# Will this change to a Trainium2 kernel pass its check?

The kernel runs 3 model parts in a row (sana, mpt1b, qwenmoe) on the 8 cores of one Trainium2 chip. It is written with Tile and Bass and kept as a source tree under src/, which a build step joins into one file. The check builds it, runs it in the instruction-level simulator with the race detector on, and compares the outputs with a reference. The source before the change passes.

## The change

~~~diff
--- a/src/common/arena.py
+++ b/src/common/arena.py
@@ -27,7 +27,7 @@
         for other, a, b, f, l in self.placed:
             assert hi <= a or b <= lo or last < f or l < first, f"{name} and {other} share bytes"
         self.placed.append((name, lo, hi, first, last))
-        self.made.append((self.nc.alloc_sbuf_tensor_at(name, list(shape), dtype, offset=self.base + lo), last))
+        self.made.append((self.nc.alloc_sbuf_tensor_at(name, list(shape), dtype, offset=self.base + lo), first, last))
         return self.made[-1][0]
 class Shelf:
     def __init__(self, arena, region, offset=0):
--- a/src/common/banks.py
+++ b/src/common/banks.py
@@ -4,6 +4,7 @@
     def __init__(self, nc, es, i):
         self.t = es.enter_context(nc.psum_tensor(f"bank{i}", [128, 512], F32))
         self.free = ()
+        self.used = False
     @property
     def f32(self):
         return self.t[:]
@@ -17,5 +18,6 @@
         bank = self.banks[self.i % len(self.banks)]
         self.i += 1
         wait(pe, *bank.free)
+        bank.used = True
         return bank
 
--- a/src/common/consts.py
+++ b/src/common/consts.py
@@ -7,7 +7,7 @@
     def __init__(self, e, shelf):
         nc, pool, dve = e.nc, e.pool, e.dve
         self.identf = shelf.put("identf", [P, P], F32, 0, 6)
-        self.ident = shelf.put("ident", [P, P], BF, 0, 6)
+        self.ident = shelf.put("ident", [P, P], BF, 0, 7)
         self.ones = shelf.put("ones", [P, P], BF, 0, 6)
         self.blocks = shelf.put("blocks", [P, P], F32, 0, 1)
         self.eps = shelf.put("eps", [P, 2], F32, 0, 6)
--- a/src/common/env.py
+++ b/src/common/env.py
@@ -15,6 +15,9 @@
         self.wide = Ring(banks[4:8])
         self.stream = Stream(tc)
         self.exchange = Exchange(tc)
-    def tensors(self, phase):
-        return [t[:] for t, last in self.arena.made if last >= phase] + [b.t[:] for b in self.banks]
+    def begin(self):
+        for bank in self.banks:
+            bank.used = False
+    def tensors(self, first, last):
+        return [t[:] for t, a, b in self.arena.made if a <= last and b >= first] + [b.t[:] for b in self.banks if b.used]
 
--- a/src/mpt1b/order.py
+++ b/src/mpt1b/order.py
@@ -4,7 +4,6 @@
     e, c, m = k.e, k.c, k.m
     Gm = prepare.make_G(e, m, k.more, "mpt1b_g_m", [m.G_read])
     down = lambda *pieces: [prepare.load_down(e, m, k.ins, i, [*k.free_sana, e.pe.at()]) for i in pieces]
-    keys = lambda *pieces: [qprep.load_keys(e, k.q, k.ins, i, [e.pe.at()]) for i in pieces]
     down(0, 1)
     QK, T, S, X, here, M, C, x2 = {}, {}, {}, {}, {}, {}, {}, {}
     def scored(t):
@@ -16,11 +15,11 @@
     for t in range(3):
         M[t] = columns.merged(e, c, m, t, x[t])
         QK[t] = qkv.queries_keys(e, c, m, t, x[t], k.gw_qkv, M[t], [lambda: scored(t - 1)] if t else [])
-        down(2 * t + 2) if t < 2 else keys(0)
+        down(2 * t + 2)
         qkv.values(e, m, t, M[t], [lambda: mixed(t - 1)] if t else [])
-        down(2 * t + 3) if t < 2 else keys(1)
+        down(2 * t + 3) if t < 2 else None
     scored(2)
-    down(6, 7)
+    down(7)
     gw = prepare.fold(e, m, "up", [Gm])
     def residual(t, *calls):
         y = attend.residual(e, m, t, k.p.y0[:, t + 1, 0:256], here[t], calls)
@@ -29,24 +28,25 @@
     residual(0)
     mixed(2)
     residual(1, lambda: send(0))
-    keys(2)
     residual(2, lambda: send(1))
-    keys(3)
     send(2)
     return x2, gw
 def first_tile(k, x2, gw):
     e, c, m, q = k.e, k.c, k.m, k.q
-    qprep.load_query(e, q, k.ins, [e.pe.at()])
+    for i in range(4):
+        qprep.load_keys(e, q, k.ins, i, [e.pe.at()])
+    qprep.load_query(e, q, k.ins, [])
     k.M = [columns.merged(e, c, m, 3, x2[0])]
-    k.H = {0: mlp.hidden(e, c, m, 0, x2[0], gw, k.M[0])}
+    H = mlp.hidden(e, c, m, 0, x2[0], gw, k.M[0])
     k.y0.send(k.p.y0_all, k.p.y0[:], [k.y0_made, x2[2]])
     qprep.load_weights(e, q, k.ins, [e.pe.at()])
     e.nc.scalar.preload_act_table_set(k.ROOTS)
     k.M += [columns.merged(e, c, m, 3 + t, x2[t]) for t in (1, 2)]
-    k.part = mlp.parts(e, m, 0, mlp.turned(e, c, m, 0, k.H[0]))
+    k.part = mlp.parts(e, m, 0, mlp.turned(e, c, m, 0, H))
+    k.H = [mlp.hidden(e, c, m, 1, x2[1], gw, k.M[1])]
     k.y0.finish()
 def last(k, t, here):
     y = mlp.summed(k.e, k.c, k.m, t, here)
-    k.y1.send(k.m.y1_all[t][:], k.m.y1[:, t, :], [y])
+    k.y1[t // 2].send(k.m.y1_all[t][:], k.m.y1[:, t, :], [y])
     return y
 
--- a/src/mpt1b/plan.py
+++ b/src/mpt1b/plan.py
@@ -6,40 +6,39 @@
         a, self.mine = e.arena, mine
         self.w_qkv = a.place("mw_qkv", "M", 0, [P, KT, 3 * COLS], BF, 0, 3)
         self.w_o = a.place("mw_o", "M", 24576, [P, KT, COLS], BF, 0, 3)
-        self.w_up = a.place("mw_up", "D", 0, [P, KT, HIDDEN], BF, 1, 5)
+        self.w_up = a.place("mw_up", "D", 20736, [P, KT, HIDDEN], BF, 1, 5)
         self.w_down = a.place("mw_down", "E", 0, [P, HT, D], BF, 3, 6)
         self.xT = [a.place(f"mxT{t}", "XT", 4608 * (5 + t), [P, KT, P], BF, 3, 3) for t in range(TILES)]
-        self.x2T = [a.place(f"mx2T{t}", "XT", 4608 * (5 + t), [P, KT, P], BF, 4, 5 if t else 4) for t in range(TILES)]
+        self.x2T = [a.place(f"mx2T{t}", "XT", 4608 * (5 + t), [P, KT, P], BF, 4, 4 + t // 2) for t in range(TILES)]
         self.mixT = [a.place(f"mmixT{t}", "XT", 4608 * (1 + t), [P, KT, P], BF, 3, 3) for t in range(TILES)]
-        self.got = [a.place(f"mgot{t}", "XT", 4608 * (1 + t), [P, 8, COLS], BF, 4, 6 if t else 5) for t in range(TILES)]
-        self.y1_all = [a.place(f"y1_all{t}", "XT", 4608 * i, [P, 8, COLS], BF, 6 if t else 5, 6) for t, i in enumerate((5, 1, 7))]
+        self.got = [a.place(f"mgot{t}", "XT", 4608 * (1 + t), [P, 8, COLS], BF, 4, 5 + t) for t in range(TILES)]
+        self.y1_all = [a.place(f"y1_all{t}", "XT", 4608 * i, [P, 8, COLS], BF, 5 + t, 6 + t // 2) for t, i in enumerate((5, 1, 7))]
         self.part = [a.place(f"mpart{i}", "XT", 4608 * 4 * i, [P, D], BF, 4, 6) for i in range(2)]
-        s = Shelf(a, "D", 40960)
+        s, end = Shelf(a, "D", 8192), Shelf(a, "D", 53504)
         self.qkN = [s.put(f"mqkN{i}", [P, 2 * COLS], BF, 3, 3) for i in range(2)]
         self.vN = s.put("mvN", [P, TILES, COLS], BF, 3, 3)
         self.qkT = s.put("mqkT", [P, 4, T], BF, 3, 3)
         self.s = [s.put(f"ms{h}", [P, T], F32, 3, 3) for h in range(2)]
         self.p = [s.put(f"mp{h}", [P, T], BF, 3, 3) for h in range(2)]
-        self.pT = [s.put(f"mpT{h}", [P, T], BF, 3, 3) for h in range(2)]
-        self.bias = s.put("mbias", [P, 2, T], F32, 1, 3)
-        s = Shelf(a, "D", 40960)
+        self.bias = end.put("mbias", [P, 2, T], F32, 1, 3)
+        self.pT = [x.put(f"mpT{h}", [P, T], BF, 3, 3) for h, x in enumerate((s, end))]
+        self.gap, self.hide = (a.place(f"m{n}", "D", 8192 + at, [P, w], F32, 1, 1) for n, at, w in (("gap", 0, T), ("hide", 1536, P)))
+        s = Shelf(a, "D", 8192)
         self.hid = [s.put(f"mhid{i}", [P, HIDDEN], BF, 4, 6) for i in range(2)]
         self.hidT = [s.put(f"mhidT{i}", [P, HT, P], BF, 4, 6) for i in range(2)]
-        self.gap = a.place("mgap", "D", 40960, [P, T], F32, 1, 1)
-        self.hide = a.place("mhide", "D", 40960 + 1536, [P, P], F32, 1, 1)
         s = small
-        self.x2 = s.put("mx2", [P, TILES, COLS], F32, 3, 6)
-        self.y1 = s.put("my1", [P, TILES, COLS], BF, 5, 6)
+        self.x2 = s.put("mx2", [P, TILES, COLS], F32, 3, 7)
+        self.y1 = s.put("my1", [P, TILES, COLS], BF, 5, 7)
         self.xc = [s.put(f"mxc{i}", [P, COLS], BF, 2, 3) for i in range(2)]
         self.own = s.put("mown", [P, 2, COLS], BF, 0, 3)
         self.slope_bf = s.put("mslope_bf", [P, 2], BF, 0, 2)
         self.slope = s.put("mslope", [P, 4], F32, 0, 2)
         self.stat = [s.put(f"mstat{i}", [P, 8], F32, 2, 3) for i in range(2 * TILES)]
         self.stats = [s.put(f"mstats{i}", [P, 8, 8], F32, 2, 4) for i in range(2 * TILES)]
-        self.tmp = [s.put(f"mtmp{i}", [P, 8], F32, 2, 5 if i > TILES else 4) for i in range(2 * TILES)]
+        self.tmp = [s.put(f"mtmp{i}", [P, 8], F32, 2, 4 + i // 5) for i in range(2 * TILES)]
         self.red = [s.put(f"mred{h}", [P, 8], F32, 3, 3) for h in range(2)]
-        self.md = [s.put(f"mmd{i}", [P, P], BF, 0, 5 if i else 4) for i in range(TILES)]
-        self.rows = [s.put(f"mrows{i}", [P, P], BF, 2, 5 if i > TILES else 4) for i in range(2 * TILES)]
+        self.md = [s.put(f"mmd{i}", [P, P], BF, 0, 4 + i // 2) for i in range(TILES)]
+        self.rows = [s.put(f"mrows{i}", [P, P], BF, 2, 4 + i // 5) for i in range(2 * TILES)]
         self.G = s.put("mG", [P, 17, 32], BF, 0, 3)
         s = Shelf(a, "W", 24576)
         self.gw_qkv = s.put("mgw_qkv", [P, 3 * COLS], BF, 3, 3)
--- a/src/mpt1b/prepare.py
+++ b/src/mpt1b/prepare.py
@@ -12,9 +12,9 @@
     for i, n in enumerate("qkv"):
         e.stream.put(f"m_{n}", [rows_of(m.w_qkv[:, :, COLS * i:COLS * i + COLS], I[f"mpt1b_w_{n}"])])
     e.stream.put("m_o", [rows_of(m.w_o[:], I["mpt1b_w_o"])])
-def load_up(e, m, I, k, after):
-    m.up_loads.append(f"m_up{k}")
-    e.stream.put(m.up_loads[-1], [(m.w_up[:, i, :], I["mpt1b_w_up"][P * i:P * i + P, :]) for i in (2 * k, 2 * k + 1)], after)
+def load_up(e, m, I, first, last, after):
+    m.up_loads.append(f"m_up{first}")
+    e.stream.put(m.up_loads[-1], [(m.w_up[:, i, :], I["mpt1b_w_up"][P * i:P * i + P, :]) for i in range(first, last)], after)
 def load_down(e, m, I, k, after):
     m.down_loads.append(f"m_down{k}")
     e.stream.put(m.down_loads[-1], [(m.w_down[:, k, :], I["mpt1b_w_down"][P * k:P * k + P, :])], after)
--- a/src/qwenmoe/plan.py
+++ b/src/qwenmoe/plan.py
@@ -8,18 +8,19 @@
         self.w_q = a.place("qw_q", "W", 16384, [P, KT, COLS], BF, 4, 6)
         self.w_kv = a.place("qw_kv", "M", 0, [P, KT, 2, COLS], BF, 4, 6)
         self.vals = a.place("qvals", "M", 16384, [P, PAIRS, 2, P], BF, 5, 6)
-        self.w_o = a.place("qw_o", "D", 32768, [P, KT, COLS], BF, 1, 6)
+        self.w_o = a.place("qw_o", "D", 0, [P, KT, COLS], BF, 1, 6)
         s = Shelf(a, "W", 28160)
         self.b3 = s.put("qb3", [B, 3 * COLS], BF, 3, 6)
         self.cs = s.put("qcs", [B, 2, 64], BF, 3, 6)
-        s = Shelf(a, "D", 49152)
+        s = Shelf(a, "D", 16384)
         self.qkv = s.put("qqkv", [B, 3 * COLS], F32, 4, 6)
-        self.rot = s.put("qrot", [B, 4, 2, 64], F32, 4, 6)
-        self.sin = s.put("qsin", [B, 4, 2, 64], F32, 4, 6)
         self.mine = s.put("qmine", [P, 2, B], BF, 4, 6)
         self.xT = s.put("qxT", [P, KT, B], BF, 4, 6)
         self.mixT = s.put("qmixT", [P, KT, B], BF, 4, 6)
-        s = Shelf(a, "D")
+        s = Shelf(a, "D", 53504)
+        self.rot = s.put("qrot", [B, 4, 2, 64], F32, 4, 6)
+        self.sin = s.put("qsin", [B, 4, 2, 64], F32, 4, 6)
+        s = Shelf(a, "D", 20736)
         self.xg = s.put("qxg", [P, KT, B], BF, 6, 6)
         self.sq = s.put("qsq", [P, KT, B], BF, 6, 6)
         self.sc = s.put("qsc", [B, 2, S + 1], F32, 6, 6)
--- a/src/sana/loads.py
+++ b/src/sana/loads.py
@@ -12,20 +12,18 @@
 def matrix(dst, w, cols):
     rest = w[2048:2240, cols].rearrange("(p j) n -> j p n", j=2)
     return [(dst[:, 0:16, :], w[0:2048, cols].rearrange("(k p) n -> p k n", p=P)), *((dst[0:96, 16 + j, :], rest[j]) for j in range(2))]
-def split(dst, w, cuts):
-    return [x for cols, at, n in cuts.parts for x in matrix(dst[:, :, at:at + n], w, cols)]
-def mix_order(dst, w, cuts):
-    main, rest = [], []
-    for cols, at, n in cuts.parts:
-        d, v = dst[:, :, at:at + n], w[:, cols]
-        f = v[0:7 * HEADS, :].rearrange("(r f) n -> r f n", f=HEADS)
-        pairs = d[:, 0:14, :].rearrange("p (r j) n -> p r j n", j=2)
-        main += [(pairs[:, :, j, :], f[:, P * j:P * j + P, :].rearrange("r p n -> p r n")) for j in range(2)]
-        main += [(d[64:112, 14, :], v[2016:2064, :]), (d[112:128, 14, :], v[2064:2080, :]), (d[:, 15, :], v[2080:2208, :])]
-        for r in range(8):
-            first = HEADS * r + 256 if r < 7 else 2208
-            rest.append((d[16 * r:16 * r + 16, 16:18, :], v[first:first + 32, :].rearrange("(j p) n -> p j n", p=16)))
-    return main, rest
+def part(dst, w, cuts, i):
+    cols, at, n = cuts.parts[i]
+    return matrix(dst[:, :, at:at + n], w, cols)
+def mix_order(dst, w, cuts, i):
+    cols, at, n = cuts.parts[i]
+    d, v = dst[:, :, at:at + n], w[:, cols]
+    f = v[0:7 * HEADS, :].rearrange("(r f) n -> r f n", f=HEADS)
+    pairs = d[:, 0:14, :].rearrange("p (r j) n -> p r j n", j=2)
+    main = [(pairs[:, :, j, :], f[:, P * j:P * j + P, :].rearrange("r p n -> p r n")) for j in range(2)]
+    main += [(d[64:112, 14, :], v[2016:2064, :]), (d[112:128, 14, :], v[2064:2080, :]), (d[:, 15, :], v[2080:2208, :])]
+    first = [HEADS * r + 256 for r in range(7)] + [2208]
+    return main, [(d[16 * r:16 * r + 16, 16:18, :], v[x:x + 32, :].rearrange("(j p) n -> p j n", p=16)) for r, x in enumerate(first)]
 def row(dst, v, cuts):
     return [(dst[:, at:at + n], v[cols].unsqueeze(0).to_broadcast((dst.shape[0], n))) for cols, at, n in cuts.parts]
 def columns(dst, x, cuts):
--- a/src/sana/mlp.py
+++ b/src/sana/mlp.py
@@ -40,7 +40,7 @@
     return e.exchange.send(f"x2{t}", [stats, *spread(p, slot, p.xt[4 + t])], slot, [m, (e.dve, centred)])
 def fold_up(e, p, ready):
     nc = e.nc
-    e.stream.wait(nc.tensor, "s_mup")
+    e.stream.wait(nc.tensor, "s_mup", "s_mup_rest")
     wait(nc.tensor, *ready)
     bank = e.side.take(nc.tensor)
     out = bank.f32[:, 0:COLS]
@@ -73,7 +73,7 @@
     return e.exchange.send(f"hid{t}", spread(p, slot, p.xt[t]), slot, [m])
 def output(e, c, p, t, arrived, meanwhile=()):
     nc, v, src = e.nc, e.nc.vector, p.xt[t]
-    e.stream.wait(nc.tensor, "s_mdown")
+    e.stream.wait(nc.tensor, "s_mdown", "s_mdown_rest")
     wait(nc.tensor, arrived, p.one[t])
     bank = e.acc.take(nc.tensor)
     out = bank.f32[:, 0:COLS]
--- a/src/sana/order.py
+++ b/src/sana/order.py
@@ -15,7 +15,9 @@
     k.more.turn(e, c)
     G = prepare.make_G(e, p, k.more)
     ready(2), head("k", 2), head("v", 0), head("v", 1, lambda: ready(3))
+    mprep.load_up(e, m, k.ins, 0, 8, [(e.dve, N[3])])
     head("v", 2), head("k", 3), head("v", 3)
+    mprep.load_up(e, m, k.ins, 8, 16, [A["k", 3]])
     here = {}
     divided = lambda t: N.__setitem__(t, state.divided(e, p, t, [A["q", t], ksum]))
     turned = lambda t: qT.__setitem__(t, state.queries(e, c, p, t, N[t]))
@@ -37,19 +39,16 @@
     return here, lambda: mixed(3)
 def tail(k, here, mixed):
     e, c, p, m = k.e, k.c, k.p, k.m
-    up = lambda i: mprep.load_up(e, m, k.ins, i, [e.pe.at()])
     e.stream.wait(e.nc.vector, "s_xo", "m_own")
     C, x2, M, H, hid, x = {}, {}, {}, {}, {}, {}
     send = lambda t: x2.__setitem__(t, mlp.send_residual(e, c, p, t, C[t]))
     for t in range(4):
         C[t] = mlp.residual(e, c, p, t, here[t], [lambda: send(t - 1)] if t else [mixed])
-        up(t)
     k.alibi = mprep.alibi(e, m, k.phase0)
     M = {t: mlp.merged(e, c, p, t, x2[t]) for t in range(2)}
     sent = lambda t: hid.__setitem__(t, mlp.send_hidden(e, c, p, t, H[t]))
     for t in range(4):
         H[t] = mlp.hidden(e, c, p, t, x2[t], k.gw, M[t], [lambda: sent(t - 1)] if t else [lambda: send(3)])
-        up(4 + t)
         if t == 1:
             e.nc.scalar.preload_act_table_set(k.ROOTS)
             M |= {t: mlp.merged(e, c, p, t, x2[t]) for t in (2, 3)}
--- a/src/sana/plan.py
+++ b/src/sana/plan.py
@@ -4,9 +4,9 @@
 class Plan:
     def __init__(self, e, small):
         a = e.arena
-        self.w = {m: a.place(f"sw_{m}", "D", 10368 * i, [P, KT, HEADS], BF, 0, 0) for i, m in enumerate("kvq")}
-        self.x = a.place("sx", "D", 31104, [P, TILES, D], BF, 0, 0)
-        self.xn = [a.place(f"sxn{i}", "D", 49024 + 4480 * i, [P, D], BF, 0, 0) for i in range(2)]
+        self.w = {m: a.place(f"sw_{m}", "D", at, [P, KT, HEADS], BF, 0, 0) for m, at in (("q", 0), ("v", 10368), ("k", 47616))}
+        self.x = a.place("sx", "D", 20736, [P, TILES, D], BF, 0, 0)
+        self.xn = [a.place(f"sxn{i}", "D", 38656 + 4480 * i, [P, D], BF, 0, 0) for i in range(2)]
         self.w |= {m: a.place(f"sw_{m}", "W", 10080 * i, [P, KT, COLS], BF, 0, 2) for i, m in enumerate(("o", "mup", "mdown"))}
         self.xt = [a.place(f"xt{i}", "XT", 4608 * i, [P, KT, P], BF, 0, 2) for i in range(8)]
         s = Shelf(a, "E")
--- a/src/sana/prepare.py
+++ b/src/sana/prepare.py
@@ -1,6 +1,6 @@
 from src.common.consts import ALU
 from src.common.ticks import wait
-from src.sana.loads import Slices, columns, matrix, mix_order, row, split
+from src.sana.loads import Slices, columns, matrix, mix_order, part, row
 def first_loads(e, p, I, gains):
     nc, put = e.nc, e.stream.put
     cuts = e.cuts = Slices(nc, nc.sync)
@@ -11,18 +11,19 @@
     tile(0), gains.load(e, p.gain_rows, p.gain_ends, "sp"), tile(1), mat("k"), tile(2), mat("v"), tile(3), mat("q")
 def late_loads(e, p, I):
     zero = e.dve.mark(e.nc.vector.memset(p.w["o"][0:64, 14, :], 0.0))
-    main, _ = mix_order(p.w["o"], I["sana_w_o"], e.cuts)
-    e.stream.put("s_o", main, [(e.dve, zero)])
+    p.zero = e.dve, zero
+    e.stream.put("s_o", mix_order(p.w["o"], I["sana_w_o"], e.cuts, 0)[0], [p.zero])
     for m in ("mup", "mdown"):
-        bias = [(p.w[m][96:97, 16, at:at + n], I[f"sana_b_{m}"][cols].unsqueeze(0)) for cols, at, n in e.cuts.parts] if m == "mdown" else []
-        e.stream.put(f"s_{m}", split(p.w[m], I[f"sana_w_{m}"], e.cuts) + bias)
-def small_loads(e, p, I):
-    here = Slices(e.nc, e.nc.gpsimd)
-    put = lambda name, pairs: e.stream.put(name, pairs, queue="pool")
+        e.stream.put(f"s_{m}", part(p.w[m], I[f"sana_w_{m}"], e.cuts, 0))
+def small_loads(e, p, I, here):
+    put = lambda name, pairs, after=(): e.stream.put(name, pairs, after, queue="pool")
     put("s_b_out", [x for i, m in enumerate(("o", "mup")) for x in row(p.b_out[:, i, :], I[f"sana_b_{m}"], here)])
     put("s_xo", columns(p.xo, I["sana_x"], here) + row(p.gm[:], I["sana_g_m"], here))
-    put("s_o_rest", mix_order(p.w["o"], I["sana_w_o"], here)[1])
-    return here
+    (_, wide), (main, narrow) = (mix_order(p.w["o"], I["sana_w_o"], here, i) for i in range(2))
+    put("s_o_rest", main + wide + narrow, [p.zero])
+    put("s_mup_rest", part(p.w["mup"], I["sana_w_mup"], here, 1))
+    bias = [(p.w["mdown"][96:97, 16, at:at + n], I["sana_b_mdown"][cols].unsqueeze(0)) for cols, at, n in here.parts]
+    put("s_mdown_rest", part(p.w["mdown"], I["sana_w_mdown"], here, 1) + bias)
 def make_G(e, p, gains):
     g, pool = e.nc.gpsimd, e.pool
     g.memset(p.own[:], 1.0)
--- a/src/schedule.py
+++ b/src/schedule.py
@@ -9,6 +9,7 @@
 from src.qwenmoe import attend as qattend, order as qwenmoe, prepare as qprep, tokens
 from src.qwenmoe.plan import Plan as QwenPlan
 from src.sana import order as sana, prepare
+from src.sana.loads import Slices
 from src.sana.plan import Plan as SanaPlan
 FIRST = ("sana_g_a", "sana_b_a")
 MORE = ("sana_g_m", "sana_b_m", "mpt1b_g_a", "mpt1b_g_m", "qwenmoe_g_a")
@@ -17,7 +18,8 @@
     def __init__(self, tc, es, ins):
         self.ins, self.e = ins, Env(tc, es)
         self.shelf = Shelf(self.e.arena, "S")
-        self.y0, self.y1, self.y2 = Home(self.e, "y0"), Spread(self.e, "y1"), Spread(self.e, "y2")
+        self.y0, self.y2 = Home(self.e, "y0"), Spread(self.e, "y2")
+        self.y1 = [Spread(self.e, f"y1_{i}") for i in range(2)]
     def start(self):
         e, ins = self.e, self.ins
         e.nc.scalar.preload_act_table_set(self.ROOTS)
@@ -29,7 +31,9 @@
         prepare.first_loads(e, p, ins, self.gains)
         self.more.load(e, p.more_rows, p.more_ends, "pool")
         prepare.late_loads(e, p, ins)
-        mprep.small_loads(e, self.m, ins, prepare.small_loads(e, p, ins))
+        here = Slices(e.nc, e.nc.gpsimd)
+        mprep.small_loads(e, self.m, ins, here)
+        prepare.small_loads(e, p, ins, here)
         mprep.load_attention(e, self.m, ins)
         prepare.clear(e, p)
         mprep.start(e, self.m)
@@ -39,24 +43,23 @@
     def second(self):
         e, c, m, q = self.e, self.c, self.m, self.q
         qprep.load_values(e, q, self.ins, [])
-        H = [mmlp.hidden(e, c, m, 1, self.x2[1], self.gw, self.M[1])]
         self.keys = [qprep.turn_keys(e, c, q, i) for i in range(8)][6:]
         x = tokens.handed_over(e, c, q, m.y1, mpt1b.last(self, 0, self.part))
-        H.append(mmlp.hidden(e, c, m, 2, self.x2[2], self.gw, self.M[2]))
+        self.H.append(mmlp.hidden(e, c, m, 2, self.x2[2], self.gw, self.M[2]))
         self.read = [e.pe.at()]
         e.nc.scalar.preload_act_table_set(self.ROOTS)
-        s = qwenmoe.Steps(self, x)
+        s, h = qwenmoe.Steps(self, x), mmlp.turned(e, c, m, 1, self.H[0])
         s.project()
-        h = mmlp.turned(e, c, m, 1, H[0])
-        here = [mmlp.parts(e, m, 1, h, [[], [s.query], [s.score], [s.soften]])]
-        h = mmlp.turned(e, c, m, 2, H[1])
-        here.append(mmlp.parts(e, m, 2, h, [[], [s.weigh], [s.mix], []]))
-        mpt1b.last(self, 1, here[0])
-        y = qattend.output(e, c, q, s.here)
-        self.y2.send(q.y2_all[:], q.y2[:], [y])
-        mpt1b.last(self, 2, here[1])
-        self.y1.finish()
+        here = mmlp.parts(e, m, 1, h, [[], [s.query], [s.score], [s.soften]])
+        h = mmlp.turned(e, c, m, 2, self.H[1])
+        self.part = mmlp.parts(e, m, 2, h, [[], [s.weigh], [s.mix], []])
+        mpt1b.last(self, 1, here)
+        self.y2.send(q.y2_all[:], q.y2[:], [qattend.output(e, c, q, s.here)])
+        self.y1[0].finish()
         self.y2.finish()
+    def third(self):
+        mpt1b.last(self, 2, self.part)
+        self.y1[1].finish()
         self.e.exchange.finish()
     def end(self, sem):
         nc = self.e.nc
@@ -76,11 +79,18 @@
                 part = k.p.y0_all[:, r - 1] if r else k.p.y0[:]
                 nc.sync.dma_start(out=y0[:, :, 256 * r:256 * r + 256], in_=part[:, :, 0:256])
                 nc.sync.dma_start(out=y0[:, :, 2048 + 24 * r:2072 + 24 * r], in_=part[:, :, 256:280])
-        done, end = {}, tc.alloc_semaphore("end")
+        y1 = lambda t: nc.sync.dma_start(out=outs[1][128 * t:128 * t + 128, :].rearrange("p (r n) -> p r n", r=8), in_=k.m.y1_all[t][:])
+        done, end = {}, tc.alloc_semaphore("end2")
         with tc.tile_critical(name="second", done=done):
+            k.e.begin()
             k.second()
-            done[end, k.end(end)] = k.e.tensors(5)
-        for t in range(3):
-            nc.sync.dma_start(out=outs[1][128 * t:128 * t + 128, :].rearrange("p (r n) -> p r n", r=8), in_=k.m.y1_all[t][:])
+            done[end, k.end(end)] = k.e.tensors(5, 6)
+        y1(0), y1(1)
         nc.sync.dma_start(out=outs[2][:, :].rearrange("p (r n) -> p r n", r=8), in_=k.q.y2_all[:])
+        done, end = {}, tc.alloc_semaphore("end3")
+        with tc.tile_critical(name="third", done=done):
+            k.e.begin()
+            k.third()
+            done[end, k.end(end)] = k.e.tensors(7, 7)
+        y1(2)
 
~~~

## Review

The diff splits one tile_critical section in src/schedule.py into sections named second and third, replaces self.y1 by a list of two Spread objects and narrows the tensors handed to each done map. This look at src/schedule.py asks in which order the loads, sections and output copies stand before the change, and which tensors the earlier sections hand over.

~~~text
$ cat -n src/schedule.py | sed -n '14,90p'
14	MORE = ("sana_g_m", "sana_b_m", "mpt1b_g_a", "mpt1b_g_m", "qwenmoe_g_a")
15	class Stack:
16	    ROOTS = "natural_log_exp_and_others"
17	    def __init__(self, tc, es, ins):
18	        self.ins, self.e = ins, Env(tc, es)
19	        self.shelf = Shelf(self.e.arena, "S")
20	        self.y0, self.y1, self.y2 = Home(self.e, "y0"), Spread(self.e, "y1"), Spread(self.e, "y2")
21	    def start(self):
22	        e, ins = self.e, self.ins
23	        e.nc.scalar.preload_act_table_set(self.ROOTS)
24	        self.c = Consts(e, self.shelf)
25	        self.gains, self.more = (Gains(e, self.shelf, n, [(v, ins[v]) for v in vs], l) for n, vs, l in (("gains", FIRST, 0), ("more_gains", MORE, 6)))
26	        p = self.p = SanaPlan(e, self.shelf)
27	        self.m, self.q = MptPlan(e, self.shelf, p.mine), QwenPlan(e)
28	        self.q.ident16 = self.c.ident[0:16, 0:16]
29	        prepare.first_loads(e, p, ins, self.gains)
30	        self.more.load(e, p.more_rows, p.more_ends, "pool")
31	        prepare.late_loads(e, p, ins)
32	        mprep.small_loads(e, self.m, ins, prepare.small_loads(e, p, ins))
33	        mprep.load_attention(e, self.m, ins)
34	        prepare.clear(e, p)
35	        mprep.start(e, self.m)
36	    def first(self):
37	        self.x2, self.gw = mpt1b.attention(self, sana.tail(self, *sana.attention(self)))
38	        mpt1b.first_tile(self, self.x2, self.gw)
39	    def second(self):
40	        e, c, m, q = self.e, self.c, self.m, self.q
41	        qprep.load_values(e, q, self.ins, [])
42	        H = [mmlp.hidden(e, c, m, 1, self.x2[1], self.gw, self.M[1])]
43	        self.keys = [qprep.turn_keys(e, c, q, i) for i in range(8)][6:]
44	        x = tokens.handed_over(e, c, q, m.y1, mpt1b.last(self, 0, self.part))
45	        H.append(mmlp.hidden(e, c, m, 2, self.x2[2], self.gw, self.M[2]))
46	        self.read = [e.pe.at()]
47	        e.nc.scalar.preload_act_table_set(self.ROOTS)
48	        s = qwenmoe.Steps(self, x)
49	        s.project()
50	        h = mmlp.turned(e, c, m, 1, H[0])
51	        here = [mmlp.parts(e, m, 1, h, [[], [s.query], [s.score], [s.soften]])]
52	        h = mmlp.turned(e, c, m, 2, H[1])
53	        here.append(mmlp.parts(e, m, 2, h, [[], [s.weigh], [s.mix], []]))
54	        mpt1b.last(self, 1, here[0])
55	        y = qattend.output(e, c, q, s.here)
56	        self.y2.send(q.y2_all[:], q.y2[:], [y])
57	        mpt1b.last(self, 2, here[1])
58	        self.y1.finish()
59	        self.y2.finish()
60	        self.e.exchange.finish()
61	    def end(self, sem):
62	        nc = self.e.nc
63	        for engine in (nc.tensor, nc.scalar, nc.vector, nc.gpsimd, nc.sync):
64	            engine.drain().then_inc(sem, 1)
65	        return 5
66	def run(tc, ins, outs):
67	    nc = tc.nc
68	    with ExitStack() as es:
69	        k = Stack(tc, es, ins)
70	        with tc.tile_critical(name="first"):
71	            k.start()
72	            k.first()
73	        y0 = outs[0][:, :].rearrange("(t p) d -> p t d", p=128)
74	        with tc.If(nc.sync.partition_id() == 0):
75	            for r in range(8):
76	                part = k.p.y0_all[:, r - 1] if r else k.p.y0[:]
77	                nc.sync.dma_start(out=y0[:, :, 256 * r:256 * r + 256], in_=part[:, :, 0:256])
78	                nc.sync.dma_start(out=y0[:, :, 2048 + 24 * r:2072 + 24 * r], in_=part[:, :, 256:280])
79	        done, end = {}, tc.alloc_semaphore("end")
80	        with tc.tile_critical(name="second", done=done):
81	            k.second()
82	            done[end, k.end(end)] = k.e.tensors(5)
83	        for t in range(3):
84	            nc.sync.dma_start(out=outs[1][128 * t:128 * t + 128, :].rearrange("p (r n) -> p r n", r=8), in_=k.m.y1_all[t][:])
85	        nc.sync.dma_start(out=outs[2][:, :].rearrange("p (r n) -> p r n", r=8), in_=k.q.y2_all[:])
~~~

src/schedule.py lines 17 to 20 build y0, y1 and y2, lines 66 to 85 run sections first and second followed by four copies, and tensors(5) reaches done on line 82. This grep, following Spread, Exchange, Stream and end(sem) from the diff, asks where the semaphores are allocated, incremented, cleared and waited on in src/.

~~~text
$ grep -rnE 'class (Spread|Home|Exchange|Stream|Ring|Arena|Consts|Steps)|alloc_semaphore|then_inc|sem_clear|wait_ge|wait_op|\.sem\b|clear\(|barrier|def finish' src
src/qwenmoe/order.py:2:class Steps:
src/sana/prepare.py:46:def clear(e, p):
src/schedule.py:34:        prepare.clear(e, p)
src/schedule.py:64:            engine.drain().then_inc(sem, 1)
src/schedule.py:79:        done, end = {}, tc.alloc_semaphore("end")
src/common/outputs.py:8:class Home:
src/common/outputs.py:21:                    g.remote_dma(dst[rows, r - 1], src[rows], self.arrive.sem, self.sent.sem, peer.peer_pid, peer.peer_routing_id, few(peer.peer_dma_mask))
src/common/outputs.py:22:                g.sem_inc(self.arrive.sem, 7 * PIECES * ENGINES)
src/common/outputs.py:24:                g.sem_inc(self.sent.sem, PIECES * ENGINES)
src/common/outputs.py:27:    def finish(self):
src/common/outputs.py:29:class Spread:
src/common/outputs.py:36:        op = g.remote_dma_broadcast_einops(dst, src, remote_sem=self.arrive.sem, local_sem=self.sent.sem, repeat="R p n -> S p R n")
src/common/outputs.py:39:    def finish(self):
src/common/arena.py:14:class Arena:
src/common/banks.py:13:class Ring:
src/common/stream.py:6:        self.ring = [[tc.alloc_semaphore(f"{name}{i}"), 0] for i in range(depth)]
src/common/stream.py:11:            self.engine.wait_ge(*slot)
src/common/stream.py:13:class Stream:
src/common/stream.py:23:            q.engine.dma_start(out=out, in_=in_, max_dma_last_dim=piece).then_inc(slot[0], 16)
src/common/stream.py:28:            engine.wait_ge(*self.landed[name])
src/common/consts.py:6:class Consts:
src/common/exchange.py:2:class Exchange:
src/common/exchange.py:17:            op = self.g.remote_dma_broadcast_einops(dst, src, remote_sem=arrive.sem, local_sem=self.sent[slot].sem, **{how: pattern})
src/common/exchange.py:21:    def finish(self):
src/common/ticks.py:3:        self.sem, self.n = tc.alloc_semaphore(name, fresh=fresh), 0
src/common/ticks.py:5:        inst.then_inc(self.sem, by)
src/common/ticks.py:13:            engine.wait_ge(tick.sem, n)
~~~

The grep pointed to src/common/outputs.py lines 8 to 39 for Home and Spread, to ticks.py lines 3 to 13, stream.py lines 6 to 28 and exchange.py lines 2 to 21. This read of outputs.py asks what Spread waits on per send, what its finish waits on, whether it counts several sends, and what changes when y1 becomes two objects.

~~~text
$ cat -n src/common/outputs.py | sed -n '1,46p'
1	from concourse.replica_groups import get_cc_xor_peer_info
2	from src.common.ticks import Tick, wait
3	ENGINES, PIECES = 8, 4
4	def few(mask):
5	    bits = [i for i in range(16) if mask >> i & 1][:ENGINES]
6	    assert len(bits) == ENGINES
7	    return sum(1 << i for i in bits)
8	class Home:
9	    def __init__(self, e, name):
10	        self.e = e
11	        self.sent, self.arrive = Tick(e.tc, f"{name}_sent"), Tick(e.tc, f"{name}_here", fresh=True)
12	    def send(self, dst, src, ready):
13	        g = self.e.nc.gpsimd
14	        wait(g, *ready)
15	        for arm in g.switch_core_id(n=128):
16	            r = arm.logical % 8
17	            if r:
18	                peer = get_cc_xor_peer_info(arm.logical, r)
19	                for i in range(PIECES):
20	                    rows = slice(32 * ((i + r) % PIECES), 32 * ((i + r) % PIECES) + 32)
21	                    g.remote_dma(dst[rows, r - 1], src[rows], self.arrive.sem, self.sent.sem, peer.peer_pid, peer.peer_routing_id, few(peer.peer_dma_mask))
22	                g.sem_inc(self.arrive.sem, 7 * PIECES * ENGINES)
23	            else:
24	                g.sem_inc(self.sent.sem, PIECES * ENGINES)
25	        self.sent.n += PIECES * ENGINES
26	        self.arrive.n += 7 * PIECES * ENGINES
27	    def finish(self):
28	        wait(self.e.nc.gpsimd, self.arrive.at(), self.sent.at())
29	class Spread:
30	    def __init__(self, e, name):
31	        self.e = e
32	        self.sent, self.arrive = Tick(e.tc, f"{name}_sent"), Tick(e.tc, f"{name}_here", fresh=True)
33	    def send(self, dst, src, ready):
34	        g = self.e.nc.gpsimd
35	        wait(g, *ready)
36	        op = g.remote_dma_broadcast_einops(dst, src, remote_sem=self.arrive.sem, local_sem=self.sent.sem, repeat="R p n -> S p R n")
37	        self.arrive.n += op.ins.remote_sem_inc()
38	        self.sent.n += g.remote_dma_broadcast_local_sem_inc
39	    def finish(self):
40	        wait(self.e.nc.gpsimd, self.arrive.at(), self.sent.at())
~~~

outputs.py lines 29 to 40 answer: finish waits for all counted arrivals and sends, so y1[0] covers tiles 0 and 1 and y1[1] tile 2. Open hazards: mw_up bytes 20736 to 53504 of region D over sx, sxn and sw_k; gap, hide and qw_o over sw_q, bias over sw_k; bank lists; query and key loads. This look asks what N and A mark and what phase0 is.

~~~text
$ cat -n src/sana/order.py | sed -n '1,62p'
1	from src.mpt1b import columns, prepare as mprep
2	from src.qwenmoe import prepare as qprep
3	from src.sana import inputs, mix, mlp, prepare, qkv, state
4	def attention(k):
5	    e, c, p, m = k.e, k.c, k.p, k.m
6	    T, A, qT, N = {}, {}, {}, {}
7	    head = lambda n, t, *calls: A.__setitem__((n, t), qkv.head_columns(e, c, p, n, t, T[t], calls))
8	    normed = lambda t: N.__setitem__(t, inputs.normed(e, c, p, t))
9	    def ready(t):
10	        T[t] = inputs.turned(e, c, p, k.gains, t, N[t])
11	        if t < 2:
12	            normed(t + 2)
13	    normed(0), k.gains.turn(e, c), normed(1)
14	    ready(0), ready(1), head("k", 0), head("k", 1)
15	    k.more.turn(e, c)
16	    G = prepare.make_G(e, p, k.more)
17	    ready(2), head("k", 2), head("v", 0), head("v", 1, lambda: ready(3))
18	    head("v", 2), head("k", 3), head("v", 3)
19	    here = {}
20	    divided = lambda t: N.__setitem__(t, state.divided(e, p, t, [A["q", t], ksum]))
21	    turned = lambda t: qT.__setitem__(t, state.queries(e, c, p, t, N[t]))
22	    mixed = lambda t: here.__setitem__(t, mix.mixed(e, p, t, [bd, qT[t]]))
23	    head("q", 0)
24	    bd, ksum = state.states(e, c, p, [A["k", 3], A["v", 3]])
25	    divided(0)
26	    head("q", 1, lambda: turned(0))
27	    divided(1)
28	    head("q", 2, lambda: mixed(0), lambda: turned(1))
29	    divided(2)
30	    head("q", 3, lambda: mixed(1), lambda: turned(2))
31	    divided(3)
32	    k.phase0 = [e.pe.at()]
33	    e.stream.wait(e.nc.tensor, "s_b_out")
34	    mixed(2)
35	    k.gw = mlp.fold_up(e, p, [G])
36	    turned(3)
37	    return here, lambda: mixed(3)
38	def tail(k, here, mixed):
39	    e, c, p, m = k.e, k.c, k.p, k.m
40	    up = lambda i: mprep.load_up(e, m, k.ins, i, [e.pe.at()])
41	    e.stream.wait(e.nc.vector, "s_xo", "m_own")
42	    C, x2, M, H, hid, x = {}, {}, {}, {}, {}, {}
43	    send = lambda t: x2.__setitem__(t, mlp.send_residual(e, c, p, t, C[t]))
44	    for t in range(4):
45	        C[t] = mlp.residual(e, c, p, t, here[t], [lambda: send(t - 1)] if t else [mixed])
46	        up(t)
47	    k.alibi = mprep.alibi(e, m, k.phase0)
48	    M = {t: mlp.merged(e, c, p, t, x2[t]) for t in range(2)}
49	    sent = lambda t: hid.__setitem__(t, mlp.send_hidden(e, c, p, t, H[t]))
50	    for t in range(4):
51	        H[t] = mlp.hidden(e, c, p, t, x2[t], k.gw, M[t], [lambda: sent(t - 1)] if t else [lambda: send(3)])
52	        up(4 + t)
53	        if t == 1:
54	            e.nc.scalar.preload_act_table_set(k.ROOTS)
55	            M |= {t: mlp.merged(e, c, p, t, x2[t]) for t in (2, 3)}
56	    qprep.load_out(e, k.q, k.ins, k.phase0)
57	    Ga = mprep.make_G(e, m, k.more, "mpt1b_g_a", [])
58	    gone = lambda t: x.__setitem__(t, columns.send(e, c, m, t, m.xT[t], C[t]))
59	    for t in range(4):
60	        y = mlp.output(e, c, p, t, hid[t], [lambda: gone(t - 2)] if t > 1 else [lambda: sent(3)] if t == 0 else [])
61	        if t > 0:
62	            C[t - 1] = columns.centred(e, m, t - 1, p.y0[:, t, 0:256], y)
~~~

order.py lines 13 to 32 and 56 show phase0 as a PE tick after head q 3, handed to alibi (line 47) and load_out (line 56); N[t] is what inputs.normed returns, until divided puts its own mark there (line 20). This look at inputs.py, named on line 8, asks which engine reads sx and writes sxn last, what N[3] marks, and which engine reads sxn.

~~~text
$ cat -n src/sana/inputs.py | sed -n '1,50p'
1	from src.common.consts import ACT, ALU, P
2	from src.common.norm import roots
3	from src.common.ticks import wait
4	from src.sana.config import EPS_COL, KT, ROWS
5	def normed(e, c, p, t):
6	    nc, v, dve = e.nc, e.nc.vector, e.dve
7	    x, bn, tmp, xn = p.x[:, t, :], p.bn[t % 2], p.tmp[t], p.xn[t % 2]
8	    e.stream.wait(v, f"x{t}")
9	    for i in range(5):
10	        m = dve.mark(v.bn_stats(out=bn[:, i, :], in_=x[:, 448 * i:448 * i + 448]))
11	    wait(v, (dve, m))
12	    got = dve.mark(v.bn_aggr(out=tmp[:, 0:2], in_=bn[:].rearrange("p i s -> p (i s)")))
13	    wait(nc.scalar, (dve, got))
14	    root = roots(e, tmp[:, 1:2], c.eps[:, EPS_COL:EPS_COL + 1], tmp[:, 2:3], tmp[:, 3:4])
15	    wait(v, (e.act, root), p.xn_free[t % 2])
16	    return dve.mark(v.tensor_scalar(out=xn[:], in0=x, scalar1=tmp[:, 0:1], scalar2=tmp[:, 3:4], op0=ALU.subtract, op1=ALU.mult))
17	SHARES = ((0, 5, "act"), (5, 10, "act"), (10, KT, "dve"))
18	def turned(e, c, p, gains, t, ready):
19	    nc, pe, xn, out, marks = e.nc, e.nc.tensor, p.xn[t % 2], p.xt[4 + t], []
20	    wait(pe, (e.dve, ready))
21	    for lo, hi, who in SHARES:
22	        bank = e.wide.take(pe)
23	        for k in range(lo, hi):
24	            src = xn[:, P * k:P * k + P] if k < 16 else xn[:, 2048:2240].rearrange("p (f j) -> p f j", j=2)[:, :, k - 16]
25	            last = pe.transpose(bank.bf16[0:ROWS[k], P * (k - lo):P * (k - lo) + P], src, c.ident[:])
26	        eng, tick = (nc.scalar, e.act) if who == "act" else (nc.vector, e.dve)
27	        m = e.pe.mark(last)
28	        wait(eng, (e.pe, m), (e.dve, gains.made))
29	        for k in range(lo, hi):
30	            r = ROWS[k]
31	            o, i = out[0:r, k, :], bank.bf16[0:r, P * (k - lo):P * (k - lo) + P]
32	            g, b = gains.column("sana_g_a", k, r), gains.column("sana_b_a", k, r)
33	            if who == "act":
34	                last = nc.scalar.activation(out=o, in_=i, func=ACT.Identity, bias=b, scale=g)
35	            else:
36	                last = nc.vector.tensor_scalar(out=o, in0=i, scalar1=g, scalar2=b, op0=ALU.mult, op1=ALU.add)
37	        bank.free = ((tick, tick.mark(last)),)
38	        marks.append(bank.free[0])
39	    p.xn_free[t % 2] = (e.pe, m)
40	    return marks[1:]
~~~

This grep follows names from the diff and from order.py (load_keys, load_query, load_weights, load_out, load_up, s_o_rest, s_mup, s_mdown, A from head_columns). It asks where each stream name is put, after which ticks and on which queue, and which engine waits for it.

~~~text
$ grep -rnE 'stream\.(put|wait)|put\("|def load_|w_(up|down|o)\b|def head_columns|free_sana|phase0|_loads' src
src/mpt1b/mlp.py:10:    e.stream.wait(pe, *m.up_loads)
src/mpt1b/mlp.py:17:            return [(m.rows[i][:], m.gw_up[:, lo:lo + 512])]
src/mpt1b/mlp.py:18:        last = project(pe, bank.f32, lambda k: m.x2T[t][:, k, :], lambda k: m.w_up[:, k, lo:lo + 512], ROWS, closing,
src/mpt1b/mlp.py:35:    e.stream.wait(pe, *m.down_loads)
src/mpt1b/mlp.py:44:            last = pe.matmul(bank.f32, m.hidT[t % 2][:, k, :], m.w_down[:, k, 512 * n:512 * n + 512], start=k == 0, stop=k == HT - 1)
src/mpt1b/order.py:6:    down = lambda *pieces: [prepare.load_down(e, m, k.ins, i, [*k.free_sana, e.pe.at()]) for i in pieces]
src/mpt1b/plan.py:8:        self.w_o = a.place("mw_o", "M", 24576, [P, KT, COLS], BF, 0, 3)
src/mpt1b/plan.py:9:        self.w_up = a.place("mw_up", "D", 0, [P, KT, HIDDEN], BF, 1, 5)
src/mpt1b/plan.py:10:        self.w_down = a.place("mw_down", "E", 0, [P, HT, D], BF, 3, 6)
src/mpt1b/plan.py:19:        self.vN = s.put("mvN", [P, TILES, COLS], BF, 3, 3)
src/mpt1b/plan.py:20:        self.qkT = s.put("mqkT", [P, 4, T], BF, 3, 3)
src/mpt1b/plan.py:24:        self.bias = s.put("mbias", [P, 2, T], F32, 1, 3)
src/mpt1b/plan.py:31:        self.x2 = s.put("mx2", [P, TILES, COLS], F32, 3, 6)
src/mpt1b/plan.py:32:        self.y1 = s.put("my1", [P, TILES, COLS], BF, 5, 6)
src/mpt1b/plan.py:34:        self.own = s.put("mown", [P, 2, COLS], BF, 0, 3)
src/mpt1b/plan.py:35:        self.slope_bf = s.put("mslope_bf", [P, 2], BF, 0, 2)
src/mpt1b/plan.py:36:        self.slope = s.put("mslope", [P, 4], F32, 0, 2)
src/mpt1b/plan.py:43:        self.G = s.put("mG", [P, 17, 32], BF, 0, 3)
src/mpt1b/plan.py:45:        self.gw_qkv = s.put("mgw_qkv", [P, 3 * COLS], BF, 3, 3)
src/mpt1b/plan.py:46:        self.gw_up = s.put("mgw_up", [P, HIDDEN], BF, 3, 5)
src/mpt1b/prepare.py:7:def small_loads(e, m, I, cuts):
src/mpt1b/prepare.py:9:    e.stream.put("m_own", [(m.own[:, i, :], I[f"mpt1b_{g}"][here].unsqueeze(0).to_broadcast((P, COLS))) for i, g in enumerate(("g_a", "g_m"))]
src/mpt1b/prepare.py:11:def load_attention(e, m, I):
src/mpt1b/prepare.py:13:        e.stream.put(f"m_{n}", [rows_of(m.w_qkv[:, :, COLS * i:COLS * i + COLS], I[f"mpt1b_w_{n}"])])
src/mpt1b/prepare.py:14:    e.stream.put("m_o", [rows_of(m.w_o[:], I["mpt1b_w_o"])])
src/mpt1b/prepare.py:15:def load_up(e, m, I, k, after):
src/mpt1b/prepare.py:16:    m.up_loads.append(f"m_up{k}")
src/mpt1b/prepare.py:17:    e.stream.put(m.up_loads[-1], [(m.w_up[:, i, :], I["mpt1b_w_up"][P * i:P * i + P, :]) for i in (2 * k, 2 * k + 1)], after)
src/mpt1b/prepare.py:18:def load_down(e, m, I, k, after):
src/mpt1b/prepare.py:19:    m.down_loads.append(f"m_down{k}")
src/mpt1b/prepare.py:20:    e.stream.put(m.down_loads[-1], [(m.w_down[:, k, :], I["mpt1b_w_down"][P * k:P * k + P, :])], after)
src/mpt1b/prepare.py:25:    m.md_free, m.up_loads, m.down_loads = [(e.dve, k)] * 3, [], []
src/mpt1b/prepare.py:35:    e.stream.wait(v, "m_own")
src/mpt1b/prepare.py:52:    w, gw, n, names = (m.w_qkv, m.gw_qkv, 3 * COLS, ("m_q", "m_k", "m_v")) if which == "qkv" else (m.w_up, m.gw_up, HIDDEN, m.up_loads)
src/mpt1b/prepare.py:53:    e.stream.wait(nc.tensor, *names)
src/mpt1b/attend.py:48:    e.stream.wait(nc.tensor, "m_o")
src/mpt1b/attend.py:52:    last = project(nc.tensor, out, lambda k: m.mixT[t][:, k, :], lambda k: m.w_o[:, k, :], ROWS, (), meanwhile)
src/main.py:9:    return spec | {"mpt1b_w_down": (ALL, None), "mpt1b_slope": (ALL,)}
src/qwenmoe/tokens.py:33:    e.stream.wait(pe, "q_q", "q_k", "q_v")
src/qwenmoe/tokens.py:35:    e.stream.wait(v, "q_b")
(126 lines in all)
~~~

inputs.py lines 8 to 16 answer: the DVE reads sx and N[3] marks its last read, PE transposes (line 25) read sxn. The stream grep was cut at 40 of 126 lines and did not show head_columns or the sana waits. This look asks who waits for s_o, s_o_rest, s_mup and s_mdown, who writes p.w, and what A marks.

~~~text
$ grep -rnE '"s_(o|mup|mdown|b_out|xo)|p\.w\[|memset\(p\.|p\.xn\b|p\.x\[|def head_columns|return \(?e\.|free_sana|p\.zero|A\[|wait\(nc\.tensor' src/sana
src/sana/mix.py:16:    return e.exchange.send(f"mix{t}", [(dst[:, 0:16, :], mine[:], "repeat", "R p j t -> S p (R j) t"),
src/sana/inputs.py:7:    x, bn, tmp, xn = p.x[:, t, :], p.bn[t % 2], p.tmp[t], p.xn[t % 2]
src/sana/inputs.py:19:    nc, pe, xn, out, marks = e.nc, e.nc.tensor, p.xn[t % 2], p.xt[4 + t], []
src/sana/mlp.py:23:    e.stream.wait(nc.tensor, "s_o", "s_o_rest")
src/sana/mlp.py:24:    wait(nc.tensor, arrived)
src/sana/mlp.py:27:    last = project(nc.tensor, out, lambda k: src[:, k, :], lambda k: p.w["o"][:, k, :], MIX_ROWS,
src/sana/mlp.py:40:    return e.exchange.send(f"x2{t}", [stats, *spread(p, slot, p.xt[4 + t])], slot, [m, (e.dve, centred)])
src/sana/mlp.py:43:    e.stream.wait(nc.tensor, "s_mup")
src/sana/mlp.py:44:    wait(nc.tensor, *ready)
src/sana/mlp.py:47:    last = column_sums(nc.tensor, out, p.G, lambda k: p.w["mup"][:, k, :], ROWS, [(p.pick[:], p.b_out[:, 1, :])])
src/sana/mlp.py:51:    return e.dve, m
src/sana/mlp.py:57:    wait(nc.tensor, arrived)
src/sana/mlp.py:61:        wait(nc.tensor, gw, rows[0])
src/sana/mlp.py:63:    last = project(nc.tensor, out, lambda k: src[:, k, :], lambda k: p.w["mup"][:, k, :], ROWS, closing,
src/sana/mlp.py:68:    return e.act, m
src/sana/mlp.py:73:    return e.exchange.send(f"hid{t}", spread(p, slot, p.xt[t]), slot, [m])
src/sana/mlp.py:76:    e.stream.wait(nc.tensor, "s_mdown")
src/sana/mlp.py:77:    wait(nc.tensor, arrived, p.one[t])
src/sana/mlp.py:80:    last = project(nc.tensor, out, lambda k: src[:, k, :], lambda k: p.w["mdown"][:, k, :], BIASED, (), meanwhile)
src/sana/mlp.py:84:    return e.dve, m
src/sana/order.py:20:    divided = lambda t: N.__setitem__(t, state.divided(e, p, t, [A["q", t], ksum]))
src/sana/order.py:24:    bd, ksum = state.states(e, c, p, [A["k", 3], A["v", 3]])
src/sana/order.py:33:    e.stream.wait(e.nc.tensor, "s_b_out")
src/sana/order.py:41:    e.stream.wait(e.nc.vector, "s_xo", "m_own")
src/sana/order.py:64:    k.free_sana = [e.pe.at(), e.act.at(), e.dve.at(), *(s.at() for s in e.exchange.sent)]
src/sana/state.py:25:    return (e.dve, m), (e.act, a)
src/sana/state.py:44:    return e.dve, m
src/sana/prepare.py:8:    mat = lambda m: put(f"s_{m}", matrix(p.w[m], I[f"sana_w_{m}"], cuts.heads)
src/sana/prepare.py:9:                        + [(p.w[m][96:97, 16, :], I[f"sana_b_{m}"][cuts.heads].unsqueeze(0))], piece=1024)
src/sana/prepare.py:10:    tile = lambda t: put(f"x{t}", [(p.x[:, t, :], xs[:, t, :])], piece=8192)
src/sana/prepare.py:13:    zero = e.dve.mark(e.nc.vector.memset(p.w["o"][0:64, 14, :], 0.0))
src/sana/prepare.py:14:    main, _ = mix_order(p.w["o"], I["sana_w_o"], e.cuts)
src/sana/prepare.py:15:    e.stream.put("s_o", main, [(e.dve, zero)])
src/sana/prepare.py:17:        bias = [(p.w[m][96:97, 16, at:at + n], I[f"sana_b_{m}"][cols].unsqueeze(0)) for cols, at, n in e.cuts.parts] if m == "mdown" else []
src/sana/prepare.py:18:        e.stream.put(f"s_{m}", split(p.w[m], I[f"sana_w_{m}"], e.cuts) + bias)
src/sana/prepare.py:22:    put("s_b_out", [x for i, m in enumerate(("o", "mup")) for x in row(p.b_out[:, i, :], I[f"sana_b_{m}"], here)])
src/sana/prepare.py:23:    put("s_xo", columns(p.xo, I["sana_x"], here) + row(p.gm[:], I["sana_g_m"], here))
src/sana/prepare.py:24:    put("s_o_rest", mix_order(p.w["o"], I["sana_w_o"], here)[1])
src/sana/prepare.py:28:    g.memset(p.own[:], 1.0)
src/sana/prepare.py:29:    m = pool.mark(g.memset(p.G[:], 0.0))
(47 lines in all)
~~~

Line 56 of src/sana/order.py calls qprep.load_out with phase0, and the diff moves the load_keys calls into first_tile in src/mpt1b/order.py, where load_query, already there, loses its PE tick. This look at src/qwenmoe/prepare.py, the module imported there as qprep, asks which queue each of these loads uses, what each waits for and where it writes.

~~~text
$ cat -n src/qwenmoe/prepare.py | sed -n '1,60p'
1	from src.common.consts import P
2	from src.common.ticks import wait
3	from src.qwenmoe.config import B, COLS
4	def rows_of(dst, w):
5	    return (dst, w[:, :].rearrange("(k p) n -> p k n", p=P))
6	def cache(dst, x):
7	    return (dst.rearrange("p i j e -> p i (j e)"), x.rearrange("b h (p j) e -> p (b h) (j e)", j=2))
8	def load_keys(e, q, I, k, after):
9	    e.stream.put(f"q_keys{k}", [cache(q.keys[:, 8 * k:8 * k + 8], I["qwenmoe_k_past"][4 * k:4 * k + 4, :, :, :])], after)
10	def load_query(e, q, I, after):
11	    e.stream.put("q_q", [rows_of(q.w_q[:], I["qwenmoe_w_q"])], after)
12	    e.stream.put("q_b", [(q.b3[:, COLS * i:COLS * i + COLS], I[f"qwenmoe_b_{n}"][:].unsqueeze(0).to_broadcast((B, COLS))) for i, n in enumerate("qkv")]
13	                 + [(q.cs[:, i, :], I[f"qwenmoe_{n}"][:, :].to_broadcast((B, 64))) for i, n in enumerate(("cos", "sin"))])
14	def load_out(e, q, I, after):
15	    e.stream.put("q_o", [rows_of(q.w_o[:], I["qwenmoe_w_o"])], after)
16	def load_weights(e, q, I, after):
17	    for i, n in enumerate("kv"):
18	        e.stream.put(f"q_{n}", [rows_of(q.w_kv[:, :, i, :], I[f"qwenmoe_w_{n}"])], after)
19	def load_values(e, q, I, after):
20	    e.stream.put("q_vals", [cache(q.vals[:], I["qwenmoe_v_past"][:, :, :, :])], after)
21	def turn_keys(e, c, q, part):
22	    nc, pe = e.nc, e.nc.tensor
23	    e.stream.wait(pe, f"q_keys{part // 2}")
24	    blocks = q.keys[:].rearrange("p i j e -> p (i j) e")[:, 8 * part:8 * part + 8, :]
25	    bank = e.turns.take(pe)
26	    for i in range(8):
27	        last = pe.transpose(bank.bf16[:, P * i:P * i + P], blocks[:, i, :], c.ident[:])
28	    eng, tick, copy = (nc.scalar, e.act, nc.scalar.copy) if part % 2 else (nc.vector, e.dve, nc.vector.tensor_copy)
29	    wait(eng, (e.pe, e.pe.mark(last)))
30	    k = tick.mark(copy(blocks.rearrange("p i e -> p (i e)"), bank.bf16))
31	    bank.free = ((tick, k),)
32	    return tick, k
~~~

The grep answers: src/sana/mlp.py line 23 waits for both s_o and s_o_rest, and the diff adds the rest names at lines 43 and 76; A stayed unshown. prepare.py lines 8 to 20 put all on the default queue, load_out waits phase0. Next, schedule.py line 80 uses done: what does tile_critical do with it?

~~~text
$ grep -rnE 'def tile_critical|\bdone\b.*(:|=)|fresh|critical.*done' lib/concourse
(library or docs, not printed)
~~~

The diff moves last(2) and hidden(1), which call mlp.summed and mlp.hidden in src/mpt1b/mlp.py, a file the stream grep printed at lines 10 to 44. This read asks which tiles and banks summed touches in the section third against tensors(7, 7), and what guards mhid and mgot when hidden(1) runs before the section second.

~~~text
$ cat -n src/mpt1b/mlp.py | sed -n '1,75p'
1	from src.common.consts import ACT, ALU
2	from src.common.project import project
3	from src.common.ticks import wait
4	from src.common.turn import turn
5	from src.mpt1b.columns import rows
6	from src.mpt1b.config import COLS, HT, ROWS, TILES
7	def hidden(e, c, m, t, arrived, gw, marks, meanwhile=()):
8	    nc, pe, s, r = e.nc, e.nc.tensor, e.nc.scalar, []
9	    i = TILES + t
10	    e.stream.wait(pe, *m.up_loads)
11	    wait(pe, arrived)
12	    for half in range(2):
13	        lo = 512 * half
14	        bank = e.acc.take(pe)
15	        def closing():
16	            wait(pe, gw, r[0])
17	            return [(m.rows[i][:], m.gw_up[:, lo:lo + 512])]
18	        last = project(pe, bank.f32, lambda k: m.x2T[t][:, k, :], lambda k: m.w_up[:, k, lo:lo + 512], ROWS, closing,
19	                       meanwhile if half else [lambda: r.append(rows(e, c, m, i, marks))])
20	        wait(s, (e.pe, e.pe.mark(last)), marks[1], m.hid_free[t % 2])
21	        k = e.act.mark(s.activation(out=m.hid[t % 2][:, lo:lo + 512], in_=bank.f32, func=ACT.Gelu_apprx_tanh, scale=m.tmp[i][:, 3:4]))
22	        bank.free = ((e.act, k),)
23	    return e.act, k
24	def turned(e, c, m, t, ready):
25	    hid = m.hid[t % 2]
26	    bank, mark = turn(e, c, [(hid[:, 128 * j:128 * j + 128], 128) for j in range(HT)], [ready])
27	    m.hid_free[t % 2] = mark
28	    v = e.nc.vector
29	    wait(v, mark, m.hidT_free[t % 2])
30	    k = e.dve.mark(v.tensor_copy(m.hidT[t % 2][:].rearrange("p j t -> p (j t)"), bank.bf16))
31	    bank.free = ((e.dve, k),)
32	    return e.dve, k
33	def parts(e, m, t, ready, between=((),) * 4):
34	    nc, pe = e.nc, e.nc.tensor
35	    e.stream.wait(pe, *m.down_loads)
36	    part, marks = m.part[t % 2], []
37	    wait(pe, ready)
38	    slot = e.exchange.slot()
39	    for n in range(4):
40	        for call in between[n]:
41	            call()
42	        bank = e.acc.take(pe)
43	        for k in range(HT):
44	            last = pe.matmul(bank.f32, m.hidT[t % 2][:, k, :], m.w_down[:, k, 512 * n:512 * n + 512], start=k == 0, stop=k == HT - 1)
45	        mark = e.pe.mark(last)
46	        eng, tick, copy = (nc.scalar, e.act, nc.scalar.copy) if n % 2 else (nc.vector, e.dve, nc.vector.tensor_copy)
47	        wait(eng, (e.pe, mark), m.part_free[t % 2])
48	        k = tick.mark(copy(part[:, 512 * n:512 * n + 512], bank.f32))
49	        bank.free = ((tick, k),)
50	        marks.append((tick, k))
51	    m.hidT_free[t % 2] = (e.pe, mark)
52	    here = e.exchange.send(f"part{t}", [(m.got[t][:], part[:], "rearrange", "R p (S n) -> S p R n")], slot, marks[2:])
53	    m.part_free[t % 2] = e.exchange.sent[slot].at()
54	    return here
55	def summed(e, c, m, t, arrived):
56	    nc, pe, v = e.nc, e.nc.tensor, e.nc.vector
57	    wait(pe, arrived)
58	    bank = e.acc.take(pe)
59	    out = bank.f32[:, 0:COLS]
60	    for r in range(8):
61	        last = pe.matmul(out, c.ident[:], m.got[t][:, r, :], start=r == 0, stop=r == 7)
62	    wait(v, (e.pe, e.pe.mark(last)))
63	    k = e.dve.mark(v.tensor_tensor(out=m.y1[:, t, :], in0=out, in1=m.x2[:, t, :], op=ALU.add))
64	    bank.free = ((e.dve, k),)
65	    return e.dve, k
~~~

The grep pointed to lib/concourse/tile_rust.pyi lines 849 to 854 for tile_critical. mlp.py lines 55 to 65 show summed touching ident, mgot, y1, x2 and a bank from e.acc.take, inside tensors(7, 7); hidden waits on hid_free. This read asks what tile_critical demands of the done map.

~~~text
$ cat -n lib/concourse/tile_rust.pyi | sed -n '849,925p'
(library or docs, not printed)
~~~

The stub at lines 849 to 855 gives the signature and not the rule for done, so that rule stays open. From the diff, the second load_up is handed A["k", 3] as its one tick and covers sw_k at 47616, and src/sana/order.py line 7 takes A from head_columns in qkv.py. What does that tick mark, and after which matmuls?

~~~text
$ cat -n src/sana/qkv.py | sed -n '1,45p'
1	from src.common.consts import ACT
2	from src.common.project import project
3	from src.common.ticks import wait
4	from src.sana.config import BIASED, HEADS
5	def head_columns(e, c, p, m, t, ready, meanwhile=()):
6	    nc, h = e.nc, p.xt[4 + t]
7	    dst = {"q": p.qN, "k": p.kN, "v": p.vN}[m][:, t, :]
8	    e.stream.wait(nc.tensor, f"s_{m}")
9	    wait(nc.tensor, *ready)
10	    bank = e.acc.take(nc.tensor)
11	    out = bank.f32[:, 0:HEADS]
12	    last = project(nc.tensor, out, lambda k: h[:, k, :], lambda k: p.w[m][:, k, :], BIASED, (), meanwhile)
13	    done = e.pe.mark(last)
14	    if m == "v":
15	        wait(nc.vector, (e.pe, done))
16	        mark = e.dve, e.dve.mark(nc.vector.tensor_copy(dst, out))
17	    else:
18	        wait(nc.scalar, (e.pe, done))
19	        mark = e.act, e.act.mark(nc.scalar.activation(out=dst, in_=out, func=ACT.Relu))
20	    bank.free = (mark,)
21	    return mark
~~~

src/sana/qkv.py lines 12 to 21 answer: A["k", 3] is an ACT tick that follows the PE mark of the last k matmul, so the second load_up follows every listed read of sw_k, sxn and sx. The done rule, the body of alibi, the stream ring and the exchange slots were not read and are weighed as open. Does the changed kernel pass the check?

## Verdict

1. The change moves D tiles, loads w_up earlier, splits sana loads over two queues and splits y1 and the section second.
2. w_up formerly waited on PE ticks in tail. Its first half ends at 20736+8*2048=37120, inside sx; it waits N[3], the DVE mark after the reads of sx (inputs.py:8-16). Its second half, to 53504, covers sxn and sw_k; it waits A["k",3], an ACT mark after the k matmuls (qkv.py:12-19), with the transposes of sxn earlier on the PE. Closed.
3. qw_o at 0 to 8192 covers sw_q; load_out waits phase0, a PE tick after head q 3 (order.py:32, 56). Closed. gap, hide and bias receive phase0 through alibi (line 47), whose body was not read; likely safe.
4. s_o and s_o_rest are awaited together (mlp.py:23); the diff adds both other rest names. Pool queue capacity is open.
5. load_query without a tick follows load_keys on the same default queue. Closed by the PE tick that load_keys waits for ahead of it on that queue, with the ring unread.
6. Each Spread keeps its own counts (outputs.py:29-40): tiles 0 and 1 finish in y1[0], tile 2 in y1[1], so a fast core's third send cannot meet the first wait. Closed.
7. summed in third touches ident, got, y1, x2 and a bank (mpt1b/mlp.py:55-65), which tensors(7, 7) covers. The rule for done is open.
8. The early w_up overwrite weighs most and comes out ordered; likely the check passes.

Forecast: passes.

## The check

~~~text
tile_stack_sana_mpt1b_qwenmoe.py: 39 modules, 1476 lines
Relative error of output 0 in the simulator: 2.710e-03
Relative error of output 1 in the simulator: 4.012e-03
Relative error of output 2 in the simulator: 4.808e-03
1 passed
~~~

## What the pass rests on

The check printed 1 passed, so the changed kernel passes. The count on which it rests most is likely that of the two Spread objects in y1: outputs.py lines 37 to 40 count per object, and a tile 2 send from a fast core could meet a shared first finish. Where does lib/concourse name SemaphoreRace, and as what kind?

~~~text
$ grep -rnE 'SemaphoreRace|RaceCondition' lib/concourse
(library or docs, not printed)
~~~

Alongside the SemaphoreRace grep, and following y1 from the diff, this grep asks where the changed tree uses y1 as an object with send or finish, to know every line that a return to one shared Spread would touch and every wait that would then count both sections' arrivals.

~~~text
$ grep -rnE '\.y1\b|Spread\(|\.finish\(\)' src
src/mpt1b/mlp.py:63:    k = e.dve.mark(v.tensor_tensor(out=m.y1[:, t, :], in0=out, in1=m.x2[:, t, :], op=ALU.add))
src/mpt1b/order.py:47:    k.y0.finish()
src/mpt1b/order.py:50:    k.y1[t // 2].send(k.m.y1_all[t][:], k.m.y1[:, t, :], [y])
src/mpt1b/plan.py:31:        self.y1 = s.put("my1", [P, TILES, COLS], BF, 5, 7)
src/schedule.py:21:        self.y0, self.y2 = Home(self.e, "y0"), Spread(self.e, "y2")
src/schedule.py:22:        self.y1 = [Spread(self.e, f"y1_{i}") for i in range(2)]
src/schedule.py:47:        x = tokens.handed_over(e, c, q, m.y1, mpt1b.last(self, 0, self.part))
src/schedule.py:58:        self.y1[0].finish()
src/schedule.py:59:        self.y2.finish()
src/schedule.py:62:        self.y1[1].finish()
src/schedule.py:63:        self.e.exchange.finish()
~~~

The greps showed SemaphoreRace as a kind of RaceCondition in race_detector.pyi line 42, and y1 built once at src/schedule.py line 22, sent at order.py line 50 and finished at schedule.py lines 58 and 62. Does one Spread shared by both sections let a tile 2 arrival meet the first finish?

The two Spread objects keep the arrivals of tile 2 off the semaphore on which y1[0].finish waits at the end of the section second. With one object for both indices, the first finish waits for the count of tiles 0 and 1 on y1_here, while a core already in the section third can send tile 2 to a core whose tile 1 arrivals are still outstanding. Those later increments can meet the earlier wait, so the race detector should raise SemaphoreRace on that semaphore.

~~~diff
--- a/src/schedule.py
+++ b/src/schedule.py
@@ -19,7 +19,7 @@
         self.ins, self.e = ins, Env(tc, es)
         self.shelf = Shelf(self.e.arena, "S")
         self.y0, self.y2 = Home(self.e, "y0"), Spread(self.e, "y2")
-        self.y1 = [Spread(self.e, f"y1_{i}") for i in range(2)]
+        self.y1 = [Spread(self.e, "y1")] * 2
     def start(self):
         e, ins = self.e, self.ins
         e.nc.scalar.preload_act_table_set(self.ROOTS)
~~~

The build should pass, and the simulator run should end in SemaphoreRace on y1_here at the gpsimd wait of the first y1 finish, because remote increments of tile 2 can meet that wait.

~~~text
tile_stack_sana_mpt1b_qwenmoe.py: 39 modules, 1476 lines
E   concourse.bass_interp.WorkerRaceCondition: Worker process crashed during simulation: 1 (exit code 1), 2 (exit code 1), 3 (exit code 1), 4 (exit code 1), 5 (exit code 1), 6 (exit code 1), 7 (exit code 1), 8 (exit code 1)
E   Worker 1 raised bass_rust.SemaphoreRace: core 4 (I-4033) increments semaphore 126:y1_here from 34 to 36 and is ordered neither after Pool (I-4007)'s wait for it >= 32 nor after core 7 (I-3481) (incremented it to 2), core 6 (I-3481) (incremented it to 4), core 5 (I-3481) (incremented it to 6), core 2 (I-3481) (incremented it to 8), core 0 (I-3481) (incremented it to 10), core 3 (I-3481) (incremented it to 12), core 4 (I-3481) (incremented it to 14), core 1 (I-3481) (incremented it to 16), core 7 (I-3979) (incremented it to 18), core 0 (I-3979) (incremented it to 20), core 6 (I-3979) (incremented it to 22), core 2 (I-3979) (incremented it to 24), core 4 (I-3979) (incremented it to 26), core 1 (I-3979) (incremented it to 28), core 3 (I-3979) (incremented it to 30), core 5 (I-3979) (incremented it to 32), which that wait counted: on hardware it may land first and be what that wait saw instead.
E   (The other workers' errors are in this exception's `raised`, and on stderr.)
1 failed
~~~

## Why

In src/schedule.py the changed kernel gives y1 two Spread objects, and src/mpt1b/order.py sends tile t through y1[t // 2]. Tiles 0 and 1 are therefore counted apart from tile 2, which is sent in the section third, after y1[0].finish. The changed kernel passed. With one shared Spread, worker 1 raised SemaphoreRace: core 4's increment of y1_here from 34 to 36 was ordered neither after Pool's wait for 32 nor after the increments which that wait counted. This try isolates the split of y1; no run isolates the moved tiles in region D, the early w_up loads or the split sana loads. In these runs, y1 held where each Spread was finished after all of its own sends, and failed where one Spread was finished between its sends.

Read before the verdict: src/schedule.py:14-90, src/common/outputs.py:1-46, src/sana/order.py:1-62, src/sana/inputs.py:1-50, src/qwenmoe/prepare.py:1-60, src/mpt1b/mlp.py:1-75, lib/concourse/tile_rust.pyi:849-925, src/sana/qkv.py:1-45.
